# Will this change to a Trainium2 kernel pass its check?

The kernel runs 3 model parts in a row (llama1b, internvit, internlm) on the 8 cores of one Trainium2 chip. It is written with Tile and Bass and kept as a source tree under src/, which a build step joins into one file. The check builds it, runs it in the instruction-level simulator with the race detector on, and compares the outputs with a reference. The source before the change passes.

## The change

~~~diff
--- a/src/common/stream.py
+++ b/src/common/stream.py
@@ -12,7 +12,7 @@
     region: str | None = None
 class Stream:
     def __init__(self, ctx, loads):
-        self.ctx, self.todo, self.here, self.gate = ctx, list(loads), {}, None
+        self.ctx, self.todo, self.here, self.begun, self.gate = ctx, list(loads), {}, set(), None
     def _start(self):
         load = self.todo.pop(0)
         a = load.parts[0][0].shape[1]
@@ -30,8 +30,9 @@
                     after(self.ctx.tc, dma, self.gate, "weights behind an exchange")
                     self.gate = None
         self.here[load.name] = view
+        self.begun.add(load.name)
     def fetch(self, name):
-        while name not in self.here:
+        while name not in self.begun:
             self._start()
     def hold(self, until, inst):
         self.fetch(until)
@@ -42,4 +43,6 @@
 def row_tiles(w, first=0, count=None):
     v = w.rearrange("(t p) n -> p t n", p=P)
     return v if count is None else v[:, :, first : first + count]
+def block(name, w, col, k, region=None):
+    return Load(name, [(row_tiles(w, 512 * col, 512)[:, 8 * k : 8 * k + 8, :], 0)], region=region)
 
--- a/src/internlm/mlp.py
+++ b/src/internlm/mlp.py
@@ -23,32 +23,33 @@
 def hidden(ctx, h, sq, r):
     nc, tile = ctx.nc, ctx.arena.tile
     hid = tile("m.hid", [P, FT, T], BF16)
-    row = r[:].unsqueeze(1).to_broadcast([P, 2, T])
-    for i in range(FT // 2):
+    for i in range(FT // 4):
         bank = {}
         for name in ("gate", "up"):
-            w = ctx.stream.take(f"m.{name}{i}")
-            bank[name] = ctx.arena.bank("m.ffn", [P, 2 * T], F32)[:, : 2 * T].rearrange("p (f t) -> p f t", f=2)
-            for f in range(2):
-                first = accumulate(nc, bank[name][:, f, :], ((w[:, k, f * P : (f + 1) * P], h[:, k, :]) for k in range(DT)))
-            if i == 0 and name == "gate":
-                ctx.stream.hold("m.up3", first)
-                ctx.stream.fetch("m.down3")
-                scale(ctx, sq, r)
-                tables.silu(nc)
-        g, s, sr = (tile("m." + n, [P, 2, T], F32) for n in ("g", "s", "sr"))
-        nc.vector.tensor_tensor(g[:], bank["gate"], row, OP.mult)
-        nc.scalar.activation(s[:], g[:], FN.Silu)
-        nc.vector.tensor_tensor(sr[:], s[:], row, OP.mult)
-        nc.vector.tensor_tensor(hid[:, 2 * i : 2 * i + 2, :], bank["up"], sr[:], OP.mult)
+            w = [ctx.stream.take(f"m.{name}{i}{k}") for k in range(2)]
+            bank[name] = ctx.arena.bank("m.ffn", [P, 4 * T], F32)[:, : 4 * T].rearrange("p (f t) -> p f t", f=4)
+            for f in range(4):
+                accumulate(nc, bank[name][:, f, :], ((w[k // 8][:, k % 8, f * P : (f + 1) * P], h[:, k, :]) for k in range(DT)))
+                if i + f == 0 and name == "gate":
+                    scale(ctx, sq, r)
+                    tables.silu(nc)
+        for a in range(0, 4, 2):
+            g, s, sr = (tile("m." + n, [P, 2, T], F32) for n in ("g", "s", "sr"))
+            row = r[:].unsqueeze(1).to_broadcast([P, 2, T])
+            nc.vector.tensor_tensor(g[:], bank["gate"][:, a : a + 2, :], row, OP.mult)
+            nc.scalar.activation(s[:], g[:], FN.Silu)
+            nc.vector.tensor_tensor(sr[:], s[:], row, OP.mult)
+            nc.vector.tensor_tensor(hid[:, 4 * i + a : 4 * i + a + 2, :], bank["up"][:, a : a + 2, :], sr[:], OP.mult)
     return hid
 def down(ctx, hid, half, part):
     nc = ctx.nc
     for i in range(2):
         w = ctx.stream.take(f"m.down{2 * half + i}")
         bank = ctx.arena.bank("m.down", [P, 4 * T], F32)[:, : 4 * T].rearrange("p (d t) -> p d t", d=4)
-        for d in range(4):
-            accumulate(nc, bank[:, d, :], ((w[:, f, d * P : (d + 1) * P], hid[:, f, :]) for f in range(FT)))
+        for fs in (range(FT - 4), range(FT - 4, FT)):
+            for d in range(4):
+                for f in fs:
+                    nc.tensor.matmul(bank[:, d, :], w[:, f, d * P : (d + 1) * P], hid[:, f, :], start=f + d == 0, stop=f == FT - 1)
         out = part[:, :, 4 * i : 4 * i + 4, :].rearrange("p s d t -> p d s t")
         (nc.scalar.copy if i else nc.vector.tensor_copy)(out, bank.rearrange("p d (s t) -> p d s t", s=8))
 def total(ctx, got, own, out):
--- a/src/internlm/plan.py
+++ b/src/internlm/plan.py
@@ -1,35 +1,32 @@
 from src.common.arena import Region
 from src.common.kinds import MESH
 from src.common.plan import Plan
-from src.common.stream import Load, row_tiles
+from src.common.stream import block
 from src.internlm.config import D, DT, FT, HALF_DT, HIDDEN, OWN, T
 SHARDS = {"internlm_w_gate": (None, MESH), "internlm_w_up": (None, MESH), "internlm_w_down": (MESH, None)}
 VECTORS = ["internlm_g_m"]
 def loads(ins):
     w = lambda name: ins["internlm_w_" + name]
-    for i in range(HIDDEN // 256):
-        for name in ("gate", "up"):
-            yield Load(f"m.{name}{i}", [(row_tiles(w(name), 256 * i, 256), 0)])
-    yield from (down(ins, i) for i in range(2, D // 512))
-def down(ins, i, region=None):
-    return Load(f"m.down{i}", [(row_tiles(ins["internlm_w_down"], 512 * i, 512), 0)], region=region)
+    for i in range(HIDDEN // 512):
+        yield from (block(f"m.{name}{i}{k}", w(name), i, k) for k in range(2) for name in ("gate", "up"))
+    yield from (block(f"m.down{i}", w("down"), i, 0) for i in range(2, D // 512))
 def ahead(ins):
-    yield from (down(ins, i, "m.wdown") for i in range(2))
+    yield from (block(f"m.down{i}", ins["internlm_w_down"], i, 0, region="m.wdown") for i in range(2))
 REGIONS = [
     Region("m.wdown", 2 * FT * 512, "l.ffn", "m.down", 2),
     Region("m.y", 2 * HALF_DT * T, "v.down", "m.ffn"),
     Region("m.h", 2 * DT * T, "m.ffn", "m.ffn"),
     Region("m.sq", 2 * HALF_DT * T, "m.ffn", "m.ffn"),
     Region("m.r", 4 * T, "m.ffn", "m.ffn"),
-    Region("m.g", 4 * 2 * T, "m.ffn", "m.ffn", 2),
-    Region("m.s", 4 * 2 * T, "m.ffn", "m.ffn", 2),
-    Region("m.sr", 4 * 2 * T, "m.ffn", "m.ffn", 2),
+    Region("m.g", 4 * 4 * T, "m.ffn", "m.ffn", 2),
+    Region("m.s", 4 * 4 * T, "m.ffn", "m.ffn", 2),
+    Region("m.sr", 4 * 4 * T, "m.ffn", "m.ffn", 2),
     Region("m.hid", 2 * FT * T, "m.ffn", "m.down"),
     Region("m.part", 2 * HALF_DT * T, "m.down", "m.down", 2),
     Region("m.got", 2 * HALF_DT * T, "m.down", "m.down", 2),
     Region("m.out", 2 * DT * OWN, "m.down", "m.down"),
     Region("m.row", 2 * D, "m.down", "m.down"),
 ]
-BANKS = {"m.sum": (6, 1, 1), "m.ffn": (0, 6, 1), "m.down": (0, 4, 1), "m.total": (4, 2, 1), "m.turn": (6, 2, 1)}
+BANKS = {"m.sum": (6, 1, 1), "m.ffn": (0, 4, 1), "m.down": (4, 2, 1), "m.total": (0, 2, 1), "m.turn": (6, 2, 1)}
 PLAN = Plan(SHARDS, VECTORS, loads, REGIONS, BANKS, ahead)
 
--- a/src/internvit/attention.py
+++ b/src/internvit/attention.py
@@ -1,12 +1,13 @@
 from src.common import softmax
 from src.common.kinds import BF16, F32, OP, P
 from src.common.order import run, steps, weave
+from src.common.tokens import OWN_VIT
 from src.internvit.config import HALF, HD, HEADS, SCALE, T, TILES
 class Attention:
     def __init__(self, ctx, heads):
         tile = ctx.arena.tile
         self.ctx, self.heads = ctx, heads
-        self.mix = tile("v.mix", [P, T], BF16)
+        self.mix, self.mixes_in = tile("v.mix", [P, T], BF16), tile("v.mixes", [P, 8, OWN_VIT], BF16)
         self.m = [tile("v.mm", [P, TILES], BF16) for _ in range(HEADS)]
     def maxes(self, h):
         ctx, hd = self.ctx, self.heads
@@ -29,6 +30,11 @@
             softmax.sums(ctx, mixed, tmp[:], rs[:], slice(0, HALF))
             ctx.nc.vector.tensor_tensor(self.mix[h * HD : (h + 1) * HD, cols], mixed[:HD, :HALF], rs[:], OP.mult)
     def run(self, fill):
+        with self.ctx.exchange.block([self.mixes_in[:]]) as block:
+            self.order(fill)
+            block.scatter(self.mixes_in[:], self.mix[:].rearrange("p (s t) -> p s t", s=8), expected_ns=3000)
+        return self.mixes_in
+    def order(self, fill):
         first, second = self.maxes(0), self.maxes(1)
         steps(first, 2)
         self.heads.turn_values()
@@ -45,5 +51,4 @@
             steps(last, 4)
             f()
         run(last)
-        return self.mix
 
--- a/src/internvit/mlp.py
+++ b/src/internvit/mlp.py
@@ -12,13 +12,13 @@
                 owners, bank = slice(4 * half, 4 * half + 4), banks[2 * f + half][:, :HALF]
                 for d in range(CT):
                     k = c * CT + d
-                    nc.tensor.matmul(bank, w[:, k, f * P : (f + 1) * P], hall[c][:, owners, d, :], start=k == 0, stop=k == DT - 1)
+                    last = nc.tensor.matmul(bank, w[:, k, f * P : (f + 1) * P], hall[c][:, owners, d, :], start=k == 0, stop=k == DT - 1)
                 if c == 0:
                     continue
                 pre = bank.rearrange("p (s t) -> p s t", s=4)
                 for out, cols in zip(hid, (slice(0, SEEN), slice(SEEN, OWN_VIT))):
                     nc.scalar.activation(out[:, f, owners, :], pre[:, :, cols], FN.Gelu_apprx_tanh, bias=bias[:, f : f + 1])
-    return [h[:].rearrange("p f s t -> p f (s t)") for h in hid]
+    return [h[:].rearrange("p f s t -> p f (s t)") for h in hid], last
 class Down:
     def __init__(self, ctx, w, xd):
         self.ctx, self.w, self.xd = ctx, w, xd
--- a/src/internvit/stages.py
+++ b/src/internvit/stages.py
@@ -21,19 +21,17 @@
         project = self.heads.project(own.tiles(self.hall), prep.w_qkv, prep.b_qkv)
         steps(project, 6)
         ctx.stream.hold("v.down", next(project))
-        ctx.stream.fetch("m.up3")
+        ctx.stream.fetch("m.gate11")
         fill = [prep.up, *late]
         run(project)
         first()
-        self.mix = Attention(ctx, self.heads).run(fill)
+        self.mixes = Attention(ctx, self.heads).run(fill)
         self.xb = own.with_bias(ctx, "v.xb", self.x, prep.bo)
     def project(self):
         ctx = self.ctx
-        mixes = ctx.arena.tile("v.mixes", [P, 8, OWN_VIT], BF16)
         self.hall2 = own.halls(ctx, "v.hall2")
-        with ctx.exchange.block([mixes[:], *(t[:] for t in self.hall2)], sems=3) as block:
-            block.scatter(mixes[:], self.mix[:].rearrange("p (s t) -> p s t", s=8), expected_ns=3000)
-            self.x1, norm = own.project(ctx, mixes, self.xb)
+        with ctx.exchange.block([t[:] for t in self.hall2], sems=2) as block:
+            self.x1, norm = own.project(ctx, self.mixes, self.xb)
             norm.center(self.x1)
             norm.spread()
             own.send(ctx, block, norm, self.hall2)
@@ -41,7 +39,9 @@
     def hidden(self):
         ctx = self.ctx
         self.xd = own.with_bias(ctx, "v.xd", self.x1, self.prep.bdown)
-        (self.hid_seen, self.hid_rest) = mlp.hidden(ctx, own.tiles(self.hall2), self.prep.w_up, self.prep.b_up)
+        (self.hid_seen, self.hid_rest), landed = mlp.hidden(ctx, own.tiles(self.hall2), self.prep.w_up, self.prep.b_up)
+        ctx.stream.hold("m.gate11", landed)
+        ctx.stream.fetch("m.down3")
         tables.exp(ctx.nc)
     def seen(self, every):
         ctx, tile = self.ctx, self.ctx.arena.tile
--- a/src/llama1b/attend.py
+++ b/src/llama1b/attend.py
@@ -17,58 +17,67 @@
     def more_loads(self):
         for i in range(2, TILES):
             self.fr.load(i)
-            self.ctx.stream.fetch(f"l.o{2 * i - 3}")
+            self.ctx.stream.fetch(f"l.o{i - 2}1")
         self.xo = front.own_rows(self.ctx)
-        self.ctx.stream.fetch("l.up1")
+        self.ctx.stream.fetch("l.up01")
     def project(self, i):
         fr = self.fr
         yield from fr.project(i)
-        self.qk[i] = self.rope.turned(fr.bank[i], i, fr.r[i])
-        self.att.values(i, fr.bank[i], fr.r[i])
+        rows = fr.rows.pop(i)
+        self.att.values(i, rows)
+        self.qk[i] = self.rope.turned(rows, i)
+        yield
     def run(self):
-        fr, att = self.fr, self.att
-        fr.turn_a(0)
-        fr.turn_b(0)
-        fr.weights()
-        run(self.project(0))
-        fr.turn_a(1)
-        fr.turn_b(1)
-        att.arrive(0, self.qk.pop(0))
-        run(att.maxes(0))
-        run(self.project(1))
-        run(att.row(0))
-        self.ctx.vectors.turn()
-        for i in range(TILES):
-            self.step(i)
-        att.sums(TILES - 1)
-        att.spread(TILES - 1)
-        return att.mix, front.own_columns(self.ctx, self.xo)
+        fr, att, ctx = self.fr, self.att, self.ctx
+        with ctx.exchange.block([att.mixes_in[:]]) as block:
+            fr.turn_a(0)
+            fr.turn_b(0)
+            fr.stats(0)
+            fr.weights()
+            run(self.project(0))
+            fr.turn_a(1)
+            fr.turn_b(1)
+            fr.stats(1)
+            att.arrive(0, self.qk.pop(0))
+            run(att.maxes(0))
+            run(self.project(1))
+            run(att.row(0))
+            fr.stats(2)
+            ctx.vectors.turn()
+            for i in range(TILES):
+                self.step(i)
+            att.sums(TILES - 1)
+            att.spread(TILES - 1)
+            block.scatter(att.mixes_in[:], att.mix[:].rearrange("p s hp t -> p s (hp t)"), expected_ns=3000)
+        return att.mixes_in, front.own_columns(ctx, self.xo)
     def step(self, i):
         fr, att = self.fr, self.att
         mixes, ahead, two = att.mixes(i), i + 1 < TILES, i + 2 < TILES
         maxes, project = att.maxes(i + 1) if ahead else iter(()), self.project(i + 2) if two else iter(())
-        if ahead:
-            att.arrive(i + 1, self.qk.pop(i + 1))
         if two:
             fr.turn_a(i + 2)
         if i:
             att.sums(i - 1)
         steps(mixes, 2)
-        steps(maxes, 2)
+        if ahead:
+            att.arrive(i + 1, self.qk.pop(i + 1))
+        steps(maxes, 1)
+        steps(mixes, 2)
+        steps(maxes, 1)
+        if two:
+            fr.turn_b(i + 2)
         if i:
             att.spread(i - 1)
         steps(mixes, 2)
-        if two:
-            fr.turn_b(i + 2)
-        for _ in range(2):
-            steps(mixes, 2)
-            steps(project, 1)
-            steps(maxes, 1)
         steps(project, 1)
+        steps(maxes, 1)
+        steps(project, 1)
+        run(maxes)
         steps(mixes, 2)
         run(project)
-        run(maxes)
         if ahead:
             run(att.row(i + 1))
         run(mixes)
+        if i + 3 < TILES:
+            fr.stats(i + 3)
 
--- a/src/llama1b/attention.py
+++ b/src/llama1b/attention.py
@@ -14,11 +14,11 @@
         softmax.blank(nc, [*self.qs, self.k, self.k0])
         softmax.ones_row(nc, self.k)
         nc.gpsimd.memset(self.v[:, :, HD:], 1.0)
-        self.mix = tile("l.mix", [P, 8, 2, OWN], BF16)
+        self.mix, self.mixes_in = tile("l.mix", [P, 8, 2, OWN], BF16), tile("l.mixes", [P, 8, 2 * OWN], BF16)
     def q(self, i):
         return self.qs[i % 2]
-    def values(self, i, bank, r):
-        self.ctx.nc.vector.tensor_scalar(self.v[:, i, :HD], bank[:, 5 * HD : 6 * HD], r[:], None, OP.mult)
+    def values(self, i, rows):
+        self.ctx.nc.gpsimd.tensor_copy(self.v[:, i, :HD], rows[:, 5 * HD : 6 * HD])
     def arrive(self, i, qk):
         ctx, nc = self.ctx, self.ctx.nc
         turns = ctx.arena.bank("l.arrive", [P, N + P], BF16)
--- a/src/llama1b/front.py
+++ b/src/llama1b/front.py
@@ -8,7 +8,7 @@
 HT = DT // 2
 class Front:
     def __init__(self, ctx):
-        self.ctx, self.x, self.xT, self.r, self.bank = ctx, {}, {}, {}, {}
+        self.ctx, self.x, self.xT, self.r, self.rows = ctx, {}, {}, {}, {}
         self.w = self.gain = None
     def load(self, i):
         self.x[i] = x = self.ctx.arena.tile("l.x", [P, D], BF16)
@@ -24,22 +24,26 @@
         g = self.gain[:, :HT].unsqueeze(2).to_broadcast([P, HT, P])
         nc.vector.tensor_tensor(xT[:, :HT, :], bank[:].rearrange("p (d t) -> p d t", d=HT), g, OP.mult)
     def turn_b(self, i):
-        ctx, nc, tile, x = self.ctx, self.ctx.nc, self.ctx.arena.tile, self.x.pop(i)
+        ctx, x = self.ctx, self.x[i]
         bank = ctx.arena.bank("l.turn", [P, HT * P], BF16)
         turn(ctx, bank, [x[:, (HT + b) * P : (HT + b + 1) * P] for b in range(HT)])
-        nc.scalar.copy(self.xT[i][:, HT:, :], bank[:].rearrange("p (d t) -> p d t", d=HT))
+        ctx.nc.scalar.copy(self.xT[i][:, HT:, :], bank[:].rearrange("p (d t) -> p d t", d=HT))
+    def stats(self, i):
+        nc, tile, x = self.ctx.nc, self.ctx.arena.tile, self.x[i]
         ss, sq = tile("l.ss", [P, 1], F32), tile("l.xsq", [P, D], BF16)
         self.r[i] = r = tile("l.r", [P, 1], F32)
         nc.scalar.activation(sq[:], x[:], FN.Square, accum_out=ss[:])
         rsqrt(nc, r[:], ss[:], D, EPS)
     def project(self, i):
         ctx = self.ctx
-        self.bank[i] = bank = ctx.arena.bank("l.proj", [P, 384], F32)
+        bank = ctx.arena.bank("l.proj", [P, 384], F32)
         xT = self.xT.pop(i)
         for k in range(DT):
             ctx.nc.tensor.matmul(bank[:, :384], xT[:, k, :], self.w[:, k, :], start=k == 0, stop=k == DT - 1)
-            if k % 4 == 3:
+            if k % 4 == 3 and k < DT - 1:
                 yield
+        self.rows[i] = rows = ctx.arena.tile("l.rows", [P, 384], BF16)
+        ctx.nc.scalar.mul(rows[:], bank[:, :384], self.r.pop(i)[:])
 def own_rows(ctx):
     xo = ctx.arena.tile("l.xo", [OWN, D], BF16)
     for place, n, first in RUNS:
--- a/src/llama1b/mlp.py
+++ b/src/llama1b/mlp.py
@@ -7,22 +7,23 @@
     hid = arena.tile("l.hid", [P, FT, T], BF16)
     r = rall[:].rearrange("p s t -> p (s t)")
     for f in range(0, FT, 2):
-        w = {name: ctx.stream.take(f"l.{name}{f // 2}") for name in ("gate", "up")}
+        if f % 4 == 0:
+            w = {(name, k): ctx.stream.take(f"l.{name}{f // 4}{k}") for k in range(2) for name in ("gate", "up")}
         units = [(name, i) for i in range(2) for name in ("gate", "up")]
         banks = {u: [arena.bank("l.ffn", [P, HALF], F32) for _ in range(2)] for u in units}
-        def fill(unit, ks):
+        def fill(unit, ks, f=f):
             name, i = unit
             for k in ks:
                 for half in range(2):
                     moving = hall[k // CT][:, 4 * half : 4 * half + 4, k % CT, :]
-                    nc.tensor.matmul(banks[unit][half][:, :HALF], w[name][:, k, i * P : (i + 1) * P], moving, start=k == 0, stop=k == DT - 1)
+                    nc.tensor.matmul(banks[unit][half][:, :HALF], w[name, k // 8][:, k % 8, (f % 4 + i) * P : (f % 4 + i + 1) * P], moving, start=k == 0, stop=k == DT - 1)
         for ks in [range(c * CT, (c + 1) * CT) for c in range(CHUNKS)] if f == 0 else [range(DT)]:
             for unit in units:
                 fill(unit, ks)
                 if ks[-1] == DT - 1 and unit[0] == "up":
                     last = evacuate(ctx, hid, f + unit[1], banks["gate", unit[1]], banks[unit], r)
         if f == 0:
-            ctx.stream.hold("l.up1", last)
+            ctx.stream.hold("l.up01", last)
             ctx.stream.fetch("v.down")
     return hid
 def evacuate(ctx, hid, f, gate, up, r):
--- a/src/llama1b/own.py
+++ b/src/llama1b/own.py
@@ -3,21 +3,20 @@
 from src.common.own import project_own
 from src.common.tokens import OWN
 from src.llama1b.config import CHUNKS, CT, D, DT, EPS
-def run(ctx, mix, xoT, gain):
+def run(ctx, mixes, xoT, gain):
     nc, tile = ctx.nc, ctx.arena.tile
-    mixes = tile("l.mixes", [P, 8, 2 * OWN], BF16)
     x1, sq = tile("l.x1", [P, DT, OWN], F32), tile("l.sq", [P, DT, OWN], BF16)
     h = [tile("l.h", [P, CT, OWN], BF16) for _ in range(CHUNKS)]
     hall = [tile("l.hall", [P, 8, CT * OWN], BF16) for _ in range(CHUNKS)]
     r, rall = tile("l.r1", [P, OWN], F32), tile("l.rall", [P, 8, OWN], F32)
     slots = {}
     def lhs(d, k):
-        if d // 2 not in slots:
-            slots[d // 2] = ctx.stream.take(f"l.o{d // 2}")
-        return slots[d // 2][:, k, (d % 2) * P : (d % 2 + 1) * P]
+        at = d // 4, k // 8
+        if at not in slots:
+            slots[at] = ctx.stream.take(f"l.o{at[0]}{at[1]}")
+        return slots[at][:, k % 8, (d % 4) * P : (d % 4 + 1) * P]
     rhs = lambda k: mixes[:, k // 2, (k % 2) * OWN : (k % 2 + 1) * OWN]
-    with ctx.exchange.block([mixes[:], *(t[:] for t in hall), rall[:]], sems=CHUNKS + 2) as block:
-        block.scatter(mixes[:], mix[:].rearrange("p s hp t -> p s (hp t)"), expected_ns=3000)
+    with ctx.exchange.block([*(t[:] for t in hall), rall[:]], sems=CHUNKS + 1) as block:
         def done(d, n, bank):
             c, cols = d // CT, slice(d, d + n)
             nc.vector.tensor_tensor(x1[:, cols, :], bank, xoT[:, cols, :], OP.add)
--- a/src/llama1b/plan.py
+++ b/src/llama1b/plan.py
@@ -1,7 +1,7 @@
 from src.common.arena import Region
 from src.common.kinds import MESH
 from src.common.plan import Plan
-from src.common.stream import Load, row_tiles
+from src.common.stream import Load, block, row_tiles
 from src.common.tokens import OWN
 from src.llama1b.config import CHUNKS, CT, D, DT, FT, HALF, HIDDEN, QT, T, TILES
 SHARDS = {
@@ -16,13 +16,12 @@
 def loads(ins):
     w = lambda name: ins["llama1b_" + name]
     yield Load("l.qkv", [(row_tiles(w("w_q")), 0), (row_tiles(w("w_k")), 256), (row_tiles(w("w_v")), 320)], cuts=2, beside=True, region="l.wqkv")
-    for i in range(D // 256):
-        yield Load(f"l.o{i}", [(row_tiles(w("w_o"), 256 * i, 256), 0)])
-    for i in range(HIDDEN // 256):
-        yield Load(f"l.gate{i}", [(row_tiles(w("w_gate"), 256 * i, 256), 0)])
-        yield Load(f"l.up{i}", [(row_tiles(w("w_up"), 256 * i, 256), 0)])
     for i in range(D // 512):
-        yield Load(f"l.down{i}", [(row_tiles(w("w_down"), 512 * i, 512), 0)])
+        yield from (block(f"l.o{i}{k}", w("w_o"), i, k) for k in range(2))
+    for i in range(HIDDEN // 512):
+        yield from (block(f"l.{name}{i}{k}", w("w_" + name), i, k) for k in range(2) for name in ("gate", "up"))
+    for i in range(D // 512):
+        yield block(f"l.down{i}", w("w_down"), i, 0)
 REGIONS = [
     Region("l.wqkv", 2 * DT * 384, "start", "l.qkv"),
     Region("l.x", 2 * D, "start", "l.qkv", 3),
@@ -31,9 +30,9 @@
     Region("l.r", 4, "start", "l.qkv", TILES),
     Region("l.xT", 2 * D, "start", "l.qkv", 2),
     Region("l.angles", 2 * TILES * 96, "start", "l.qkv"),
-    Region("l.turned", 4 * 96, "l.qkv", "l.qkv", 2),
-    Region("l.ra", 4 * 320, "l.qkv", "l.qkv", 2),
-    Region("l.rb", 4 * 320, "l.qkv", "l.qkv", 2),
+    Region("l.rows", 2 * 384, "l.qkv", "l.qkv", 2),
+    Region("l.ra", 2 * 320, "l.qkv", "l.qkv", 2),
+    Region("l.rb", 2 * 320, "l.qkv", "l.qkv", 2),
     Region("l.qk", 2 * 320, "l.qkv", "l.qkv", 2),
     Region("l.q", 2 * 512, "start", "l.qkv", 2),
     Region("l.k", 2 * T, "start", "l.qkv"),
@@ -44,8 +43,8 @@
     Region("l.p", 2 * 512, "l.qkv", "l.qkv", 3),
     Region("l.ls", 4 * 512, "l.qkv", "l.qkv", 2),
     Region("l.rs", 4 * 512, "l.qkv", "l.qkv", 2),
-    Region("l.mix", 2 * 8 * 192, "l.qkv", "l.own"),
-    Region("l.mixes", 2 * 8 * 192, "l.qkv", "l.own"),
+    Region("l.mix", 2 * 8 * 192, "start", "l.own"),
+    Region("l.mixes", 2 * 8 * 192, "start", "l.own"),
     Region("l.xo", 2 * D, "start", "l.qkv"),
     Region("l.xoT", 2 * DT * OWN, "l.qkv", "l.own"),
     Region("l.x1", 4 * DT * OWN, "l.own", "v.own"),
--- a/src/llama1b/rope.py
+++ b/src/llama1b/rope.py
@@ -1,4 +1,4 @@
-from src.common.kinds import BF16, F32, OP, P
+from src.common.kinds import BF16, OP, P
 from src.llama1b.config import GROUP_HEADS, HD, TILES
 HEADS = GROUP_HEADS + 1
 HALF = HD // 2
@@ -11,18 +11,17 @@
             nc.scalar.dma_start(out=self.table[:, :, i, :], in_=ctx.ins["llama1b_" + name].rearrange("(i p) e -> p i e", p=P))
     def negate(self):
         self.ctx.nc.gpsimd.tensor_scalar(self.table[:, :, 1, :], self.table[:, :, 2, :], -1.0, None, OP.mult)
-    def turned(self, bank, i, r):
+    def turned(self, rows, i):
         nc, tile = self.ctx.nc, self.ctx.arena.tile
-        t = tile("l.turned", [P, 3, HALF], F32)
-        nc.gpsimd.tensor_scalar(t[:], self.table[:, i, :, :], r[:], None, OP.mult)
-        v = bank[:, : HEADS * HD].rearrange("p (h s e) -> p h s e", h=HEADS, s=2)
-        straight, crossed = tile("l.ra", [P, HEADS, 2, HALF], F32), tile("l.rb", [P, HEADS, 2, HALF], F32)
+        t = self.table[:, i, :, :]
+        v = rows[:, : HEADS * HD].rearrange("p (h s e) -> p h s e", h=HEADS, s=2)
+        straight, crossed = tile("l.ra", [P, HEADS, 2, HALF], BF16), tile("l.rb", [P, HEADS, 2, HALF], BF16)
         cos = t[:, 0:1, :].unsqueeze(1).to_broadcast([P, HEADS, 2, HALF])
         nc.vector.tensor_tensor(straight[:], v, cos, OP.mult)
         for s in range(2):
             sin = t[:, 1 + s : 2 + s, :].to_broadcast([P, HEADS, HALF])
             nc.vector.tensor_tensor(crossed[:, :, s, :], v[:, :, 1 - s, :], sin, OP.mult)
         out = tile("l.qk", [P, HEADS, HD], BF16)
-        nc.gpsimd.tensor_tensor(out[:].rearrange("p h (s e) -> p h s e", s=2), straight[:], crossed[:], OP.add)
+        nc.vector.tensor_tensor(out[:].rearrange("p h (s e) -> p h s e", s=2), straight[:], crossed[:], OP.add)
         return out
 
--- a/src/schedule.py
+++ b/src/schedule.py
@@ -71,8 +71,8 @@
         hand_over(ctx, leave, vit)
         vit.attend(lambda: leave.deliver(0), [lambda: leave.add(2), lambda: leave.add(3)])
         vit.project()
+        vit.hidden()
         leave.deliver(1)
-        vit.hidden()
         every = internlm.inputs_tile(ctx)
         own = vit.seen(every)
         internlm.finish(ctx, internlm.hidden(ctx, every), own, vit.deliver)
~~~

## Review

The diff moves the mixes scatter of both attention phases into an earlier exchange block, changes stream names and regroups banks. The first question is how Stream places loads, which slots and queues it uses, and what hold and fetch do, since the diff edits src/common/stream.py.

~~~text
$ cat -n src/common/stream.py | sed -n '1,50p'
1	from dataclasses import dataclass
2	from src.common.kinds import BF16, P
3	from src.common.order import after
4	SLOT = 8192
5	SLOTS = 12
6	@dataclass(frozen=True)
7	class Load:
8	    name: str
9	    parts: list
10	    cuts: int = 1
11	    beside: bool = False
12	    region: str | None = None
13	class Stream:
14	    def __init__(self, ctx, loads):
15	        self.ctx, self.todo, self.here, self.gate = ctx, list(loads), {}, None
16	    def _start(self):
17	        load = self.todo.pop(0)
18	        a = load.parts[0][0].shape[1]
19	        b = max(at + src.shape[2] for src, at in load.parts)
20	        arena = self.ctx.arena
21	        slot = arena.tile(load.region, [P, a * b], BF16) if load.region else arena.ring("weights", [P, SLOT // 2], BF16, SLOTS)
22	        view = slot[:, : a * b].rearrange("p (a b) -> p a b", a=a)
23	        nc, n = self.ctx.nc, a // load.cuts
24	        for c in range(load.cuts):
25	            for i, (src, at) in enumerate(load.parts):
26	                queue = nc.gpsimd if load.beside and i else nc.sync
27	                k = slice(c * n, (c + 1) * n)
28	                dma = queue.dma_start(out=view[:, k, at : at + src.shape[2]], in_=src[:, k, :])
29	                if self.gate is not None:
30	                    after(self.ctx.tc, dma, self.gate, "weights behind an exchange")
31	                    self.gate = None
32	        self.here[load.name] = view
33	    def fetch(self, name):
34	        while name not in self.here:
35	            self._start()
36	    def hold(self, until, inst):
37	        self.fetch(until)
38	        self.gate = inst
39	    def take(self, name):
40	        self.fetch(name)
41	        return self.here.pop(name)
42	def row_tiles(w, first=0, count=None):
43	    v = w.rearrange("(t p) n -> p t n", p=P)
44	    return v if count is None else v[:, :, first : first + count]
~~~

Stream takes slots for loads without a region from a ring "weights" of 12 slots of 8192 bytes, starts loads in list order on nc.sync (on nc.gpsimd the parts after the first of a load marked beside), and gates the first DMA started after a hold. The diff moves leave.deliver(1) after vit.hidden() in src/schedule.py; which phases and exchanges surround it, and in which order?

~~~text
$ cat -n src/schedule.py | sed -n '1,80p'
1	from itertools import chain
2	from src.common import consts, tables, vectors
3	from src.common.arena import Arena
4	from src.common.consts import Consts
5	from src.common.ctx import Ctx
6	from src.common.exchange import Exchange
7	from src.common.kinds import ACT, DVE, PE, POOL, SP
8	from src.common.order import run, steps
9	from src.common.stream import SLOT, SLOTS, Stream
10	from src.common.vectors import Vectors
11	from src.internlm import stages as internlm
12	from src.internlm.plan import PLAN as INTERNLM
13	from src.internvit import own as vit_own
14	from src.internvit.plan import PLAN as INTERNVIT
15	from src.internvit.stages import Vit
16	from src.llama1b import stages as llama1b
17	from src.llama1b.plan import PLAN as LLAMA1B
18	STAGES = "start l.qkv l.own l.ffn l.down v.qkv v.own v.ffn v.down m.ffn m.down end".split()
19	PLANS = [LLAMA1B, INTERNVIT, INTERNLM]
20	def shards():
21	    return {name: spec for plan in PLANS for name, spec in plan.shards.items()}
22	def services(tc, stack, ins, outs):
23	    regions = consts.regions("start", "end") + vectors.regions("vec", "start", "l.qkv", "end") + vectors.regions("first", "start", "start", "l.qkv")
24	    regions += list(chain(*(p.regions for p in PLANS)))
25	    banks = {"vec": (2, 1, 1)} | {k: v for p in PLANS for k, v in p.banks.items()}
26	    ctx = Ctx(tc, ins, outs)
27	    ctx.arena = Arena(tc, stack, regions, banks, STAGES, low=SLOT * SLOTS)
28	    ctx.stream = Stream(ctx, chain(LLAMA1B.loads(ins), INTERNLM.ahead(ins), INTERNVIT.loads(ins), INTERNLM.loads(ins)))
29	    ctx.exchange = Exchange(tc)
30	    ctx.pid = tc.nc.sync.partition_id()
31	    return ctx
32	def hand_over(ctx, leave, vit):
33	    tables.exp(ctx.nc)
34	    vit.prep.qkv()
35	    vit.enter(leave.y)
36	    with ctx.exchange.block([*leave.outs(), *(t[:] for t in vit.hall)], sems=6) as block:
37	        run(leave.quarter(0))
38	        leave.send(block, 0)
39	        second = leave.quarter(1)
40	        steps(second, 6)
41	        leave.add(0)
42	        steps(second, 1)
43	        vit.norm.mean(vit.x, 0)
44	        run(second)
45	        leave.send(block, 1)
46	        third, fourth = leave.quarter(2), leave.quarter(3)
47	        steps(third, 6)
48	        leave.add(1)
49	        steps(third, 1)
50	        vit.norm.mean(vit.x, 1)
51	        vit.norm.center(vit.x)
52	        run(third)
53	        steps(fourth, 1)
54	        vit.norm.spread()
55	        vit_own.send(ctx, block, vit.norm, vit.hall)
56	        leave.send(block, 2)
57	        run(fourth)
58	        leave.send(block, 3)
59	def run_all(tc, stack, ins, outs):
60	    ctx = services(tc, stack, ins, outs)
61	    nc = tc.nc
62	    with tc.manual_schedule(engines={PE, ACT, DVE, POOL, SP}):
63	        tables.exp(nc)
64	        first = Vectors(ctx, "first", ["llama1b_g_a"], nc.scalar)
65	        first.load()
66	        ctx.consts = Consts(ctx)
67	        ctx.vectors = Vectors(ctx, "vec", list(chain(*(p.vectors for p in PLANS))), nc.sync)
68	        attend = llama1b.begin(ctx, first)
69	        leave = llama1b.run(ctx, attend)
70	        vit = Vit(ctx)
71	        hand_over(ctx, leave, vit)
72	        vit.attend(lambda: leave.deliver(0), [lambda: leave.add(2), lambda: leave.add(3)])
73	        vit.project()
74	        leave.deliver(1)
75	        vit.hidden()
76	        every = internlm.inputs_tile(ctx)
77	        own = vit.seen(every)
78	        internlm.finish(ctx, internlm.hidden(ctx, every), own, vit.deliver)
~~~

hand_over (src/schedule.py:36) opens a block over leave.outs() and vit.hall with sems=6, and deliver(1) stood at line 74 before vit.hidden(). The stream chains the llama loads, the ahead loads, the vit loads and the internlm loads (line 28). Where are the llama regions and banks declared, and which live across the stages?

~~~text
$ cat -n src/llama1b/plan.py | sed -n '26,90p'
26	REGIONS = [
27	    Region("l.wqkv", 2 * DT * 384, "start", "l.qkv"),
28	    Region("l.x", 2 * D, "start", "l.qkv", 3),
29	    Region("l.xsq", 2 * D, "start", "l.qkv"),
30	    Region("l.ss", 4, "start", "l.qkv", 2),
31	    Region("l.r", 4, "start", "l.qkv", TILES),
32	    Region("l.xT", 2 * D, "start", "l.qkv", 2),
33	    Region("l.angles", 2 * TILES * 96, "start", "l.qkv"),
34	    Region("l.turned", 4 * 96, "l.qkv", "l.qkv", 2),
35	    Region("l.ra", 4 * 320, "l.qkv", "l.qkv", 2),
36	    Region("l.rb", 4 * 320, "l.qkv", "l.qkv", 2),
37	    Region("l.qk", 2 * 320, "l.qkv", "l.qkv", 2),
38	    Region("l.q", 2 * 512, "start", "l.qkv", 2),
39	    Region("l.k", 2 * T, "start", "l.qkv"),
40	    Region("l.k0", 2 * T, "start", "l.qkv"),
41	    Region("l.v", 2 * 128 * TILES, "start", "l.qkv"),
42	    Region("l.m", 2 * 8, "l.qkv", "l.qkv", 2),
43	    Region("l.mm", 2 * 4, "l.qkv", "l.qkv", 2),
44	    Region("l.p", 2 * 512, "l.qkv", "l.qkv", 3),
45	    Region("l.ls", 4 * 512, "l.qkv", "l.qkv", 2),
46	    Region("l.rs", 4 * 512, "l.qkv", "l.qkv", 2),
47	    Region("l.mix", 2 * 8 * 192, "l.qkv", "l.own"),
48	    Region("l.mixes", 2 * 8 * 192, "l.qkv", "l.own"),
49	    Region("l.xo", 2 * D, "start", "l.qkv"),
50	    Region("l.xoT", 2 * DT * OWN, "l.qkv", "l.own"),
51	    Region("l.x1", 4 * DT * OWN, "l.own", "v.own"),
52	    Region("l.sq", 2 * DT * OWN, "l.own", "l.own"),
53	    Region("l.h", 2 * CT * OWN, "l.own", "l.ffn", CHUNKS),
54	    Region("l.hall", 2 * CT * T, "l.own", "l.ffn", CHUNKS),
55	    Region("l.r1", 4 * OWN, "l.own", "l.ffn"),
56	    Region("l.rall", 4 * T, "l.own", "l.ffn"),
57	    Region("l.g", 4 * HALF, "l.ffn", "l.ffn", 2),
58	    Region("l.s", 4 * HALF, "l.ffn", "l.ffn", 2),
59	    Region("l.sr", 4 * HALF, "l.ffn", "l.ffn", 2),
60	    Region("l.hid", 2 * FT * T, "l.ffn", "l.down"),
61	    Region("l.part", 2 * QT * T, "l.down", "v.qkv", 2),
62	    Region("l.got", 2 * QT * T, "l.down", "v.qkv", 4),
63	    Region("l.y", 2 * DT * OWN, "l.down", "v.own"),
64	    Region("l.yrow", D, "v.qkv", "v.ffn", 2),
65	]
66	BANKS = {
67	    "l.turn": (0, 1, 1),
68	    "l.row": (0, 1, 1),
69	    "l.proj": (1, 1, 1),
70	    "l.arrive": (1, 1, 1),
71	    "l.mixed": (2, 2, 1),
72	    "l.max": (4, 2, 1),
73	    "l.scores": (6, 2, 1),
74	    "l.own": (0, 4, 1),
75	    "l.n.sum": (4, 1, 1),
76	    "l.ffn": (0, 8, 1),
77	    "l.down": (0, 5, 1),
78	    "l.total": (5, 1, 1),
79	    "l.total_late": (3, 1, 1),
80	    "l.yturn": (3, 1, 1),
81	}
82	PLAN = Plan(SHARDS, VECTORS, loads, REGIONS, BANKS)
~~~

src/schedule.py:74 held leave.deliver(1) ahead of vit.hidden(), and the diff puts it behind. The change also moves scatters of l.mixes and v.mixes into blocks of their own. The question here is which regions and banks src/internvit/plan.py sets, and to which stage each region lives.

~~~text
$ cat -n src/internvit/plan.py | sed -n '10,75p'
10	SHARDS |= {"internvit_w_down": (MESH, None)}
11	VECTORS = ["internvit_" + name for name in ("b_q", "b_k", "b_v", "g_a", "b_a", "b_o", "ls_a", "g_m", "b_m", "b_up", "b_down", "ls_m")]
12	def loads(ins):
13	    w = lambda name: ins["internvit_" + name]
14	    yield Load("v.qkv", [(row_tiles(w(f"w_{name}")), 128 * i) for i, name in enumerate("qkv")])
15	    for i in range(2):
16	        yield Load(f"v.o{i}", [(row_tiles(w("w_o"), 512 * i, 512), 0)])
17	    yield Load("v.up", [(row_tiles(w("w_up")), 0)])
18	    yield Load("v.down", [(row_tiles(w("w_down")), 0)])
19	REGIONS = [
20	    Region("v.bqkv", 4 * 3, "l.down", "v.qkv"),
21	    Region("v.bup", 4 * FT, "l.down", "v.ffn"),
22	    Region("v.bo", 4 * DT, "l.down", "v.own"),
23	    Region("v.bdown", 4 * DT, "l.down", "v.down"),
24	    Region("v.h", 2 * CT * OWN_VIT, "l.down", "v.ffn", 2),
25	    Region("v.hall", 2 * CT * T, "l.down", "v.qkv", 2),
26	    Region("v.hall2", 2 * CT * T, "v.own", "v.ffn", 2),
27	    Region("v.xb", 4 * DT * OWN_VIT, "v.qkv", "v.own"),
28	    Region("v.q", 2 * T, "l.ffn", "v.qkv", HEADS),
29	    Region("v.k", 2 * T, "l.ffn", "v.qkv", HEADS),
30	    Region("v.k0", 2 * T, "l.ffn", "v.qkv", HEADS),
31	    Region("v.v", 2 * 128 * TILES, "l.ffn", "v.qkv", HEADS),
32	    Region("v.vT", 2 * T, "v.qkv", "v.qkv"),
33	    Region("v.m", 2 * 2 * TILES, "v.qkv", "v.qkv", HEADS),
34	    Region("v.mm", 2 * TILES, "v.qkv", "v.qkv", HEADS),
35	    Region("v.p", 2 * HALF, "v.qkv", "v.qkv", 3),
36	    Region("v.ls", 4 * HALF, "v.qkv", "v.qkv", 2),
37	    Region("v.rs", 4 * HALF, "v.qkv", "v.qkv", 2),
38	    Region("v.mix", 2 * T, "v.qkv", "v.own"),
39	    Region("v.mixes", 2 * T, "v.qkv", "v.own"),
40	    Region("v.x1", 4 * DT * OWN_VIT, "v.own", "v.down"),
41	    Region("v.x1b", 2 * DT * OWN_VIT, "v.own", "v.own"),
42	    *norms.regions("v.n", DT, OWN_VIT, "l.down", "v.own"),
43	    Region("v.hids", 2 * FT * 8 * SEEN, "v.ffn", "v.down"),
44	    Region("v.hidr", 2 * FT * 8 * REST, "v.ffn", "v.down"),
45	    Region("v.xd", 4 * DT * OWN_VIT, "v.ffn", "m.down"),
46	    Region("v.seen", 2 * DT * 8 * SEEN, "v.down", "v.down"),
47	    Region("v.seengot", 2 * DT * 8 * SEEN, "v.down", "v.down"),
48	    Region("v.part", 2 * DT * 8 * REST, "v.down", "m.ffn"),
49	    Region("v.sum", 2 * DT * REST, "v.down", "m.down"),
50	    Region("v.yf", 4 * DT * REST, "v.down", "m.down"),
51	    Region("v.y", 2 * DT * OWN_VIT, "v.down", "m.down"),
52	    Region("v.ys", 2 * DT * SEEN, "v.down", "m.down"),
53	    Region("v.yrow", 2 * D, "m.ffn", "m.down"),
54	]
55	BANKS = {
56	    "v.fold": (7, 1, 1),
57	    "v.n.sum": (6, 2, 1),
58	    "v.proj": (0, 6, 1),
59	    "v.max": (0, 3, 1),
60	    "v.row": (3, 1, 1),
61	    "v.scores": (4, 2, 1),
62	    "v.mixed": (6, 2, 1),
63	    "v.own": (0, 2, 1),
64	    "v.ffn": (0, 8, 1),
65	    "v.seen": (0, 2, 1),
66	    "v.rest": (2, 4, 1),
67	    "v.add": (6, 1, 1),
68	    "v.turn": (7, 1, 1),
69	}
70	PLAN = Plan(SHARDS, VECTORS, loads, REGIONS, BANKS)
~~~

The llama plan ends Region l.y at stage v.own (line 63) but l.yrow at v.ffn (line 64), while deliver(1) now follows vit.hidden(), whose v.hids, v.hidr and v.xd begin at v.ffn (src/internvit/plan.py:43-45). Which tiles and banks does deliver read?

~~~text
$ cat -n src/llama1b/leave.py | sed -n '1,80p'
1	from src.common import output
2	from src.common.kinds import BF16, F32, OP, P
3	from src.common.matmul import add_up
4	from src.common.order import run, steps
5	from src.common.tokens import OWN, RUNS
6	from src.llama1b import mlp
7	from src.llama1b.config import D, DT, QT
8	class Leave:
9	    def __init__(self, ctx, x1, hid):
10	        tile = ctx.arena.tile
11	        self.ctx, self.x1, self.hid = ctx, x1, hid
12	        self.y = tile("l.y", [P, DT, OWN], BF16)
13	        self.part = {}
14	        self.got = [tile("l.got", [P, 8, QT * OWN], BF16) for _ in range(4)]
15	    def outs(self):
16	        return [t[:] for t in self.got]
17	    def quarter(self, q):
18	        self.part[q] = self.ctx.arena.tile("l.part", [P, 8, QT, OWN], BF16)
19	        return mlp.down(self.ctx, self.hid, q, self.part[q])
20	    def source(self, q):
21	        return self.part[q][:].rearrange("p s d t -> p s (d t)")
22	    def send(self, block, q):
23	        block.scatter(self.got[q][:], self.source(q), expected_ns=9000)
24	    def add(self, q):
25	        bank = self.ctx.arena.bank("l.total" if q < 2 else "l.total_late", [P, QT * OWN], F32)[:, : QT * OWN]
26	        add_up(self.ctx, bank, self.got[q])
27	        self.residual(slice(q * QT, (q + 1) * QT), bank)
28	    def residual(self, d, total):
29	        total = total.rearrange("p (d t) -> p d t", t=OWN)
30	        self.ctx.nc.vector.tensor_tensor(self.y[:, d, :], total, self.x1[:, d, :], OP.add)
31	    def deliver(self, half):
32	        ctx, n = self.ctx, D // 2
33	        row = ctx.arena.tile("l.yrow", [OWN, n], BF16)
34	        output.rows(ctx, "l.yturn", row, self.y[:, half * 2 * QT : (half + 1) * 2 * QT, :])
35	        output.deliver(ctx, f"y0_rows{half}", ctx.outs[0][:, half * n : (half + 1) * n], row[:], RUNS, f"out{half}")
~~~

The llama plan ends l.y at v.own and l.yrow at v.ffn, and the bank l.yturn is (3, 1, 1). The question here is how the arena places regions whose stages do not overlap.

~~~text
$ cat -n src/common/arena.py | sed -n '1,80p'
1	from dataclasses import dataclass
2	from math import prod
3	from concourse import bass
4	from src.common.kinds import BANK, SIZE
5	SBUF_BYTES = 207 * 1024
6	ALIGN = 64
7	@dataclass(frozen=True)
8	class Region:
9	    name: str
10	    bytes: int
11	    first: str
12	    last: str
13	    slots: int = 1
14	    @property
15	    def whole(self):
16	        return -(-self.bytes // ALIGN) * ALIGN * self.slots
17	def place(regions, stages, low):
18	    when = {r.name: (stages.index(r.first), stages.index(r.last)) for r in regions}
19	    meet = lambda a, b: when[a][0] <= when[b][1] and when[b][0] <= when[a][1]
20	    span = lambda r: when[r.name][1] - when[r.name][0]
21	    orders = (lambda r: (when[r.name][0], -r.whole), lambda r: (-span(r), -r.whole), lambda r: (-r.whole * (span(r) + 1), r.name))
22	    def fill(order):
23	        at = {}
24	        for r in sorted(regions, key=order):
25	            spot = low
26	            for a, b in sorted((at[q.name], at[q.name] + q.whole) for q in regions if q.name in at and meet(q.name, r.name)):
27	                if spot + r.whole <= a:
28	                    break
29	                spot = max(spot, b)
30	            at[r.name] = spot
31	        return max(at[r.name] + r.whole for r in regions), at
32	    need, at = min((fill(order) for order in orders), key=lambda x: x[0])
33	    assert need <= SBUF_BYTES, f"{need} bytes a partition of {SBUF_BYTES}"
34	    return at
35	class Arena:
36	    def __init__(self, tc, stack, regions, banks, stages, low):
37	        self.sbuf = stack.enter_context(tc.tile_pool(name="sbuf", bufs=1))
38	        self.psum = stack.enter_context(tc.tile_pool(name="psum", bufs=1, space=bass.MemoryType.PSUM))
39	        self.regions = {r.name: r for r in regions}
40	        self.at = place(regions, stages, low)
41	        self.banks = banks
42	        self.low = low
43	    def tile(self, name, shape, dtype):
44	        r = self.regions[name]
45	        assert prod(shape[1:]) * SIZE[dtype] <= r.bytes, f"{name}: {shape}"
46	        return self.sbuf.tile(list(shape), dtype, tag=name, name=name.replace(".", "_"), bufs=r.slots, offset=self.at[name])
47	    def ring(self, name, shape, dtype, slots):
48	        assert prod(shape[1:]) * SIZE[dtype] * slots <= self.low
49	        return self.sbuf.tile(list(shape), dtype, tag=name, name=name, bufs=slots, offset=0)
50	    def bank(self, name, shape, dtype):
51	        first, slots, wide = self.banks[name]
52	        assert prod(shape[1:]) * SIZE[dtype] <= BANK * wide and first + slots * wide <= 8, name
53	        padded = [shape[0], BANK * wide // SIZE[dtype]]
54	        t = self.psum.tile(padded, dtype, tag=name, name=name.replace(".", "_"), bufs=slots, offset=first * BANK)
55	        return t
~~~

The diff opens ctx.exchange.block around whole attention phases and sets sems to CHUNKS + 1 and 2. The question here is what src/common/exchange.py does at block entry and how semaphores are picked.

~~~text
$ cat -n src/common/exchange.py | sed -n '1,80p'
1	from contextlib import contextmanager
2	from src.common.kinds import GROUP, OP
3	class Block:
4	    def __init__(self, cc, shared_ins):
5	        self.cc, self.shared_ins, self.free = cc, list(shared_ins), list(cc.sems)
6	    def _send(self, out, src, expected_ns, **form):
7	        landed = self.free.pop(0)
8	        inc = self.cc.remote_dma_broadcast_einops(out, src, remote_sem=landed, **form)
9	        return self.cc.wait_inc(landed, inc, acquire=[out], acquire_for_writing=self.shared_ins, expected_ns=expected_ns)
10	    def gather(self, out, src, expected_ns=None):
11	        return self._send(out, src, expected_ns, repeat="R p n -> S p R n")
12	    def gather_rows(self, out, src, expected_ns=None):
13	        return self._send(out, src, expected_ns, repeat="R p n -> S (R p) n")
14	    def scatter(self, out, src, expected_ns=None):
15	        return self._send(out, src, expected_ns, rearrange="R p S n -> S p R n")
16	    def scatter_rows(self, out, src, rows, expected_ns=None):
17	        return self._send(out, src, expected_ns, rearrange="R (S p) n -> S (R p) n", sizes={"p": rows})
18	    def reduce(self, out, src, expected_ns=None):
19	        return self._send(out, src, expected_ns, reduce="R p S n -> S p n", op=OP.add)
20	class Exchange:
21	    def __init__(self, tc):
22	        self.tc = tc
23	    @contextmanager
24	    def block(self, outs, ins=(), sems=1, stream=None):
25	        with self.tc.collective(replica_groups=GROUP, shared_outs=list(outs), shared_ins=list(ins), sems=sems, stream=stream) as cc:
26	            yield Block(cc, ins)
27	    def gather(self, out, src, **kw):
28	        with self.block([out]) as b:
29	            b.gather(out, src, **kw)
30	    def gather_rows(self, out, src, **kw):
31	        with self.block([out]) as b:
32	            b.gather_rows(out, src, **kw)
33	    def scatter(self, out, src, **kw):
34	        with self.block([out]) as b:
35	            b.scatter(out, src, **kw)
36	    def scatter_rows(self, out, src, rows, **kw):
37	        with self.block([out]) as b:
38	            b.scatter_rows(out, src, rows, **kw)
39	    def reduce(self, out, src, stream=None, **kw):
40	        with self.block([out], [src], stream=stream) as b:
41	            b.reduce(out, src, **kw)
~~~

deliver reads self.y (src/llama1b/leave.py:34), place lets regions share bytes when their stages do not meet (arena.py:19), and l.y ends at v.own while v.xd, v.hids, v.hidr begin at v.ffn. Which constants and which remaining Region lines set the sizes needed to place l.y beside them?

~~~text
$ grep -rnE '^[A-Z][A-Z0-9_, ]* = [^{["]|Region\([^"]|Region\("[^lvm]|def regions|^VECTORS = ' src
src/internvit/config.py:1:T, D, HD, EPS = 640, 1024, 64, 1e-6
src/internvit/config.py:2:HEADS = 2
src/internvit/config.py:3:SCALE = 0.125
src/internvit/config.py:4:TILES = T // 128
src/internvit/config.py:5:DT = D // 128
src/internvit/config.py:6:CT = DT // 2
src/internvit/config.py:7:FT = 512 // 128
src/internvit/config.py:8:HALF = T // 2
src/internvit/plan.py:11:VECTORS = ["internvit_" + name for name in ("b_q", "b_k", "b_v", "g_a", "b_a", "b_o", "ls_a", "g_m", "b_m", "b_up", "b_down", "ls_m")]
src/internvit/plan.py:70:PLAN = Plan(SHARDS, VECTORS, loads, REGIONS, BANKS)
src/internlm/config.py:1:T, D, EPS = 96, 2048, 1e-6
src/internlm/config.py:2:OWN = T // 8
src/internlm/config.py:3:HALF_DT = D // 256
src/internlm/config.py:4:DT = D // 128
src/internlm/config.py:5:HIDDEN = 1024
src/internlm/config.py:6:FT = HIDDEN // 128
src/internlm/plan.py:7:VECTORS = ["internlm_g_m"]
src/internlm/plan.py:34:PLAN = Plan(SHARDS, VECTORS, loads, REGIONS, BANKS, ahead)
src/common/tokens.py:2:FIRST, SEEN, REST = 16, 12, 68
src/common/tokens.py:3:OWN = FIRST + SEEN + REST
src/common/tokens.py:4:OWN_VIT = SEEN + REST
src/common/tokens.py:5:RUNS = ((0, FIRST, 0), (FIRST, SEEN, CORES * FIRST), (FIRST + SEEN, REST, CORES * (FIRST + SEEN)))
src/common/rank0.py:3:ARMS = 128
src/common/arena.py:5:SBUF_BYTES = 207 * 1024
src/common/arena.py:6:ALIGN = 64
src/common/stream.py:4:SLOT = 8192
src/common/stream.py:5:SLOTS = 12
src/common/kinds.py:2:BF16, F32 = mybir.dt.bfloat16, mybir.dt.float32
src/common/kinds.py:3:FN, OP, AXIS = mybir.ActivationFunctionType, mybir.AluOpType, mybir.AxisListType
src/common/kinds.py:4:PE, ACT, DVE, POOL, SP = (getattr(mybir.EngineType, n) for n in ("PE", "Activation", "DVE", "Pool", "SP"))
src/common/kinds.py:5:P = 128
src/common/kinds.py:6:CORES = 8
src/common/kinds.py:8:BANK = 2048
src/common/kinds.py:10:MESH = ("core_a", "core_b", "hbm")
src/common/order.py:2:DONE = object()
src/common/consts.py:3:NEG = -1e30
src/common/consts.py:4:def regions(first, last):
src/common/consts.py:5:    small = lambda name, n: Region("const." + name, n, first, last)
src/common/vectors.py:3:def regions(key, first, turned, last):
src/common/vectors.py:4:    return [Region(key + ".rows", 256, first, turned), Region(key + ".cols", 4 * P, first, last), Region(key + ".colb", 2 * P, first, last)]
(68 lines in all)
~~~

The last list gave OWN as 96 and OWN_VIT as 80, the vit and internlm constants and the vec regions, but was cut at 40 of 68 lines and shows neither src/llama1b/config.py nor the norms regions nor the sizes of the consts regions. Which sizes do these set, so that l.y can be placed beside v.xd, v.hids and v.hidr?

~~~text
$ grep -rnE 'small\(|llama1b/config.py|^(T|D|CHUNKS|QT|FT|CT|HALF|HT|HIDDEN|TILES|DT)[A-Z_, ]* = |Region\([^"]|norms\.regions|return \[.*(, first|, last)|Region\(.*first' src
src/internvit/config.py:1:T, D, HD, EPS = 640, 1024, 64, 1e-6
src/internvit/config.py:4:TILES = T // 128
src/internvit/config.py:5:DT = D // 128
src/internvit/config.py:6:CT = DT // 2
src/internvit/config.py:7:FT = 512 // 128
src/internvit/config.py:8:HALF = T // 2
src/internvit/plan.py:42:    *norms.regions("v.n", DT, OWN_VIT, "l.down", "v.own"),
src/internlm/config.py:1:T, D, EPS = 96, 2048, 1e-6
src/internlm/config.py:3:HALF_DT = D // 256
src/internlm/config.py:4:DT = D // 128
src/internlm/config.py:5:HIDDEN = 1024
src/internlm/config.py:6:FT = HIDDEN // 128
src/common/order.py:2:DONE = object()
src/common/consts.py:5:    small = lambda name, n: Region("const." + name, n, first, last)
src/common/consts.py:6:    return [small("ident", 256), small("ones", 256), small("behind_t", 256), small("behind_k", 256), small("work", 512)]
src/common/vectors.py:4:    return [Region(key + ".rows", 256, first, turned), Region(key + ".cols", 4 * P, first, last), Region(key + ".colb", 2 * P, first, last)]
src/common/norms.py:6:        Region(key + ".sq", 2 * big, first, last),
src/common/norms.py:7:        Region(key + ".c", 4 * big, first, last),
src/common/norms.py:8:        Region(key + ".mean", 4 * row, first, last),
src/common/norms.py:9:        Region(key + ".r", 4 * row, first, last),
src/llama1b/config.py:1:T, D, HD, EPS = 768, 2048, 64, 1e-6
src/llama1b/config.py:4:TILES = T // 128
src/llama1b/config.py:5:DT = D // 128
src/llama1b/config.py:6:HIDDEN = 1024
src/llama1b/config.py:7:FT = HIDDEN // 128
src/llama1b/config.py:8:HALF = T // 2
src/llama1b/config.py:9:CHUNKS = 4
src/llama1b/config.py:10:CT = DT // CHUNKS
src/llama1b/config.py:11:QT = DT // 4
src/llama1b/front.py:8:HT = DT // 2
src/llama1b/rope.py:4:HALF = HD // 2
~~~

The grep gave the missing sizes: CHUNKS 4, QT 4, consts 1536 bytes. By span order l.y lies at 98304 + 30336, after l.yrow (26240 plus 4096), and v.hids [v.ffn, v.down] also lands at 98304 + 30336. Sharing follows; deliver(1) reads l.y after v.hids is taken. What does docs/ say of how Tile releases a tile whose offset another tag overlaps?

~~~text
$ grep -rnE '([Rr]eleas|overlap|offset=).*(tile|slot|pool|offset)|pending.zero|start=True|zero region|start flag' docs
(library or docs, not printed)
~~~

The grep named docs/trainium-docs/programming-models/02-tile.md lines 48 to 61 for placed tiles: a first write waits for earlier tiles on the same bytes. It also named 02-psum.md lines 105 to 173 for the matmul flags. What exactly is waited for, by tile or byte, and what happens when an overlapped older tile is used later?

~~~text
$ cat -n docs/trainium-docs/programming-models/02-tile.md | sed -n '46,68p'
(library or docs, not printed)
~~~

The same docs grep named 02-psum.md for the group check. The diff's down in src/internlm/mlp.py starts with f + d == 0 alone, yet stops once for each d, so d=0 closes before d=1 adds its last four tiles. Does the simulator accept this order in one bank?

~~~text
$ cat -n docs/trainium-docs/memories/02-psum.md | sed -n '153,174p'
(library or docs, not printed)
~~~

02-tile.md shows that a tile's first write waits for the last use of every earlier tile on its bytes, whole tile by whole tile. 02-psum.md shows a check that rejects start=False with no open group unless skipped; the skip setting was not read, so that hazard stays open. Does the build find the cycle between l.y and v.hids?

## Verdict

1. The change runs leave.deliver(1) after vit.hidden(). It reads l.y (leave.py:34), whose Region ends at v.own (llama1b/plan.py:63). Previously it ran before hidden.
2. place in src/common/arena.py shares bytes between regions whose stages do not meet. By hand, its order by span needs least. Above low=98304, l.yrow is 26240 to 30336, l.y 30336 to 33408 (16*96*2=3072), and v.hids [v.ffn, v.down], 768 bytes, 30336 to 31104. v.hidr needs 4352 and goes elsewhere.
3. Tile makes the first write of v.hids wait for the last use of l.y, now deliver(1), although that reads other bytes of l.y.
4. That write is the first scalar activation in internvit/mlp.py. deliver(1) uses bank l.yturn (3,1,1), which v.ffn (0,8,1) covers. Bank 3 is free only after later activations on the same scalar queue, behind the waiting one. manual_schedule keeps the order, so the wait closes a cycle. This weighs most: likely the build reports a deadlock.
5. Memory: v.qkv needs 109056 of 113664 bytes above low, so it likely fits.
6. Open: internlm down closes d=0 before d=1 resumes with start=False; the simulator's group check may raise, but only after a successful build.
7. Open: the exchange blocks around both attentions. mix and mixes of llama now start at "start"; the collective's own waits were not read. Stream order matches the take order for llama's gate and up blocks; internlm takes gate i1 before up i0, though the stream lists it after. The holds over 12 slots were not worked through.

Forecast: deadlock.

## The check

~~~text
tile_stack_llama1b_internvit_internlm.py: 42 modules, 1509 lines
E   concourse.bass_interp.DeadlockException: Deadlock detected!
E   Tile v_hids_3106 (needed by I-3152, InstActivation from src/internvit/mlp.py:20) is waiting for a slot of tag 'v.hids' of pool 'sbuf' (bufs=1); live tiles on the bytes of that tag's free slots: l_y_1973.
E   Tile l_yturn_3204 (needed by I-3205, InstMatmult from src/common/output.py:9) is waiting for a slot of tag 'l.yturn' of pool 'psum' (bufs=1); live tiles on the bytes of that tag's free slots: v_ffn_3113.
E   If tiles on the same bytes must be live at the same time, give one of them other bytes, for example with offset= or a larger ring window.
Core 0 deadlocked waiting for tile slot v_hids_3106 (space=SB, bytes=98304, tag=Some("v.hids_sbuf_95")) in I-3152
Core 0 deadlocked waiting for tile slot l_yturn_3204 (space=PSUM, bytes=262144, tag=Some("l.yturn_psum_98")) in I-3205
(cores stuck: [0]; every core's waits and its program are in check.log)
1 failed
~~~

## Finding the cause

The output answered yes: the build stops on v_hids_3106, waiting for l_y_1973, and on l_yturn_3204, waiting for v_ffn_3113, which is the cycle named in the verdict. The group check was not reached and remains open. Does the kernel build and pass once Region l.y keeps its bytes to the end of stage v.ffn?

The scheduler names v_hids_3106, needed by the activation at src/internvit/mlp.py:20, waiting for l_y_1973, and l_yturn_3204, needed by the matmul at src/common/output.py:9, waiting for v_ffn_3113. The change to src/schedule.py puts leave.deliver(1) after vit.hidden(). Region l.y still ends at v.own (src/llama1b/plan.py:63 before the change), so place in src/common/arena.py lays v.hids, which begins at v.ffn, on its bytes. The activation that first writes v.hids must wait for the last read of l.y, the transposes of deliver(1). Their bank l.yturn (3,1,1) lies inside v.ffn (0,8,1), and a v.ffn bank is still live there until the activations, held in queue behind the first one, have read it. Neither side can proceed.

~~~diff
--- a/src/llama1b/plan.py
+++ b/src/llama1b/plan.py
@@ -59,7 +59,7 @@
     Region("l.hid", 2 * FT * T, "l.ffn", "l.down"),
     Region("l.part", 2 * QT * T, "l.down", "v.qkv", 2),
     Region("l.got", 2 * QT * T, "l.down", "v.qkv", 4),
-    Region("l.y", 2 * DT * OWN, "l.down", "v.own"),
+    Region("l.y", 2 * DT * OWN, "l.down", "v.ffn"),
     Region("l.yrow", D, "v.qkv", "v.ffn", 2),
 ]
 BANKS = {
~~~

With l.y kept to v.ffn, v.hids, v.hidr and v.xd get other bytes, the activation should no longer wait for deliver(1), and this deadlock should be gone. Memory likely still fits. The likely result is a pass; the group check in internlm down is the main remaining doubt.

~~~text
tile_stack_llama1b_internvit_internlm.py: 42 modules, 1509 lines
E   concourse.bass_interp.WorkerFailure: Worker process crashed during simulation: 1 (exit code 1), 2 (exit code 1), 3 (exit code 1), 4 (exit code 1), 5 (exit code 1), 6 (exit code 1), 7 (exit code 1), 8 (exit code 1)
E   Worker 1 raised RuntimeError: I-3877: start=False matmul into m_down_3856 outside an open accumulation group in that PSUM bank (none started, already stopped, or the data belongs to another group): missing start=True?
E   caused by RuntimeError: in instruction I-3877: OpDebugInfo(OpDebugInfoData { op_name: None, tensorizer_id: None, filename: Some("tile_stack_llama1b_internvit_internlm.py"), lineno: Some(1022), bass_funcname: Some("internlm_mlp__down"), kernel_name: Some("test_tile_stack_llama1b_internvit_internlm:timed_kernel"), 
E   (The other workers' errors are in this exception's `raised`, and on stderr.)
1 failed
~~~

The kernel now builds, so the slot deadlock is gone, but it does not pass: I-3877 in internlm_mlp__down is a start=False matmul into m_down_3856 outside an open group. That is the group-check hazard left open in the verdict. Does one group over the whole bank, stopped on its last matmul, satisfy the simulator and the comparison?

Worker 1 raises at I-3877, in down of src/internlm/mlp.py: a start=False matmul into m_down_3856 finds no open group. The change replaces one accumulate per d by two passes over f, FT - 4 first tiles and then the last 4, for four values of d in one bank. start is set on f + d == 0 alone, so one group is opened for the bank. stop is set at f == FT - 1 for each d, so d=0 closes that group in the second pass, and d=1 then goes on with start=False at f=4 while nothing is open. The single start clears the bits of the whole bank, so the first matmul of each other d overwrites and later ones add. With this single start and the group check on, the group has to stay open until d=3 and f=7, the last matmul.

~~~diff
--- a/src/internlm/mlp.py
+++ b/src/internlm/mlp.py
@@ -49,7 +49,7 @@
         for fs in (range(FT - 4), range(FT - 4, FT)):
             for d in range(4):
                 for f in fs:
-                    nc.tensor.matmul(bank[:, d, :], w[:, f, d * P : (d + 1) * P], hid[:, f, :], start=f + d == 0, stop=f == FT - 1)
+                    nc.tensor.matmul(bank[:, d, :], w[:, f, d * P : (d + 1) * P], hid[:, f, :], start=f + d == 0, stop=f + d == FT + 2)
         out = part[:, :, 4 * i : 4 * i + 4, :].rearrange("p s d t -> p d s t")
         (nc.scalar.copy if i else nc.vector.tensor_copy)(out, bank.rearrange("p d (s t) -> p d s t", s=8))
 def total(ctx, got, own, out):
~~~

With FT 8, f + d reaches FT + 2 = 10 only at f=7 and d=3, so one group covers all 32 matmuls of the bank and the group check should no longer raise. The outputs likely match the reference and the check likely passes.

~~~text
tile_stack_llama1b_internvit_internlm.py: 42 modules, 1509 lines
Relative error of output 0 in the simulator: 4.260e-03
Relative error of output 1 in the simulator: 5.365e-03
Relative error of output 2 in the simulator: 6.621e-03
1 passed
~~~

The fix was run again with one part left out at a time (lines of the changed kernel):
- src/internlm/mlp.py:52: needed; without it: E   concourse.bass_interp.WorkerFailure: Worker process crashed during simulation: 1 (exit code 1), 2 (exit code 1), 3 (exit code 1), 4 (exit code 1), 5 (exit code 1), 6 (exit code 1), 7 (exit code 1)
- src/llama1b/plan.py:62: needed; without it: E   concourse.bass_interp.DeadlockException: Deadlock detected!

## Why

With leave.deliver(1) after vit.hidden(), l.y is read after v.hids is first written, while Region l.y ended at v.own and v.hids lay on its bytes. The build deadlocked: v_hids_3106, needed by an activation, waited for l_y_1973, and l_yturn_3204, needed by a matmul of deliver, waited for v_ffn_3113, which activations queued behind the first had yet to read. Taking the longer region out of the final fix brought a deadlock back.

The first try left stop at f == FT - 1 in down of src/internlm/mlp.py: d=0 closed the bank's only group, and I-3877 raised. One stop on the bank's last matmul then passed.

With l.y ending at v.own, deliver(1) before vit.hidden() passed and the changed kernel with it after deadlocked; with l.y ending at v.ffn and that stop corrected, it passed after.

Read before the verdict: src/common/stream.py:1-50, src/schedule.py:1-80, src/llama1b/plan.py:26-90, src/internvit/plan.py:10-75, src/llama1b/leave.py:1-80, src/common/arena.py:1-80, src/common/exchange.py:1-80, docs/trainium-docs/programming-models/02-tile.md:46-68, docs/trainium-docs/memories/02-psum.md:153-174.
